# Will this change to a Trainium2 kernel pass its check?

The kernel runs 4 model parts in a row (eva02, gmlpl, whispd, pythia410) on the 8 cores of one Trainium2 chip. It is written with Tile and Bass and kept as a source tree under src/, which a build step joins into one file. The check builds it, runs it in the instruction-level simulator with the race detector on, and compares the outputs with a reference. The source before the change passes.

## The change

~~~diff
--- a/src/gmlpl/plan.py
+++ b/src/gmlpl/plan.py
@@ -34,9 +34,9 @@
         t, n = zone.take, len(c.WAVES[w])
         self.name, self.tiles, self.n = w, c.WAVES[w], n
         self.tokens = slice(self.tiles[0] * 128, self.tiles[-1] * 128 + 128)
-        self.part = t(f"g_part_{w}", [128, n, c.D])
         parts, width = range(c.PARTS[w]), c.D // c.PARTS[w]
         self.xn = [t(f"g_xn{i}_{w}", [c.OWN, width]) for i in parts]
+        self.part = t(f"g_part_{w}", [128, n, c.D])
         self.out = t(f"g_out_{w}", [c.OWN, c.D])
         self.ln = NormBuffers(zone, f"g_ln_{w}", c.OWN, c.D, k.power)
         self.rows = [t(f"g_rows{i}_{w}", [128, n, width]) for i in parts]
--- a/src/pythia410/cache.py
+++ b/src/pythia410/cache.py
@@ -22,8 +22,8 @@
             done.append(s.dve(nc.vector.tensor_copy(dst, ps)))
     s.keep(done, p.kt, *env.arena.homes(banks))
     return done
-def clear(env, p):
-    env.nc.gpsimd.memset(p.qd[:], 0.0)
+def clear(env, s, p):
+    s.keep(s.dve(env.nc.vector.memset(p.qd[:], 0.0)), p.qd)
 def tables(env, p):
     nc, n = env.nc, c.ROT
     both = [c.B, 2, 2, n]
--- a/src/schedule.py
+++ b/src/schedule.py
@@ -115,31 +115,31 @@
         m.gather(w.mix[:], STATS)
     down.rest(env.fill)
     enter = Enter(env, g, k, gb)
-    with meet(env, "a", gb.rows[0][:], w.pays[:]) as m:
+    with meet(env, "a", gb.rows[0][:], w.pays[:], eb.land[:, 2:3, :]) as m:
         norm = OwnNorm(env, gb)
         eva.finish(env, k, e, "b", 2, norm)
         whisp.cross_enter(env, k, w, lambda s: norm.apply(s, eb.out, None))
         m.gather(gb.xn[0][:], SPREAD, a=16)
         whisp.cross_attend(env, k, w)
         m.scatter(w.pay[:], "R (S a) n -> S a R n", a=wc.OWN)
+        m.scatter(eb.part[:, 2:3, :], a=16)
     wload.output_weights(env, w, stream, "co", after=w.mixt)
     pload.keys(env, q, stream, pcache.CHUNKS[3:])
     pload.down(env, q, stream, 1)
     pload.attention_weights(env, q, stream, after=w.pays)
-    with meet(env, "a", w.xn[:], gb.st_all[:], eb.land[:, 2:3, :]) as m:
+    with meet(env, "a", w.xn[:], gb.st_all[:]) as m:
         whisp.join(env, k, w, enter)
         m.gather(w.xn2[:], whisp.TO_ALL)
         m.gather(gb.st_rows[:], STATS)
-        m.scatter(eb.part[:, 2:3, :], a=16)
     pload.up(env, q, stream, after=w.xn)
     pload.values(env, q, stream, 1)
     pload.bias_rows(env, q, stream)
     gmlp.store(env, ga)
     eva.columns(env, k, q.cols)
-    pythia.turn_keys(env, k, q, pcache.CHUNKS[:3], warmers=3)
-    pcache.clear(env, q)
+    pythia.turn_keys(env, k, q, pcache.CHUNKS[:3])
+    eva.finish_rest(env, k, e, 1)
     with meet(env, "a", w.land[:, 0, :], w.y[:]) as m:
-        whisp.feed_forward(env, k, w)
+        whisp.feed_forward(env, k, w, lambda s: pcache.clear(env, s, q))
         m.scatter(w.pd[:], whisp.TO_OWNERS, a=wc.OWN)
         whisp.seed_finish(env, k, w)
         gmlp.norm_gate(env, k, g, "b")
@@ -147,7 +147,6 @@
         whisp.finish(env, k, w)
         m.gather(w.y2own[:], whisp.TO_ALL)
     pload.values(env, q, stream, 0, after=w.y)
-    eva.finish_rest(env, k, e, 1)
     pcache.tables(env, q)
     GmlpPieces(env, g, k, gb).output(env.fill)
     eva.pieces(env, 3)
--- a/src/whispd/steps.py
+++ b/src/whispd/steps.py
@@ -67,10 +67,10 @@
         other.out(s, 5, other.stats(s))
         s.keep(t, p.xn2)
         s.keep(low, a.pairs[0])
-def feed_forward(env, k, p, idle=0):
+def feed_forward(env, k, p, beside):
     with Section(env, "whisp_ffn") as s:
-        warm(env, s, k, idle)
         ready = turn(env, s, p, k, p.xn, p.ht, (4, 6), "g_m", "b_m", None)
+        beside(s)
         warm(env, s, k, 3)
         s.keep(s.now("pe"), p.xn)
         prime(env, s, k, Act.Gelu_apprx_tanh)
~~~

## Review

The change reorders a tile allocation, moves a scatter between meetings, moves a clear to another engine and moves finish_rest. In which order do the meetings in the first 80 lines of src/schedule.py stand before the change?

~~~text
$ cat -n src/schedule.py | sed -n '1,80p'
1	from concourse import mybir
2	from concourse.mybir import dt
3	from src.common.constants import Constants
4	from src.common.env import Env
5	from src.common.exchange import SPREAD, STATS, meet
6	from src.common.stream import Stream
7	from src.common.warm import Fill
8	from src.eva02 import config as ec
9	from src.eva02 import load as eload
10	from src.eva02 import steps as eva
11	from src.eva02.attention import Pipeline
12	from src.eva02.ffn import LastSlot, normalize
13	from src.eva02.pieces import Pieces as EvaPieces
14	from src.eva02.plan import Plan as EvaPlan
15	from src.gmlpl import config as gc
16	from src.gmlpl import load as gload
17	from src.gmlpl import steps as gmlp
18	from src.gmlpl.enter import OwnNorm
19	from src.gmlpl.output import own_rows
20	from src.gmlpl.pieces import Enter, Pieces as GmlpPieces
21	from src.gmlpl.plan import Plan as GmlpPlan
22	from src.pythia410 import cache as pcache
23	from src.pythia410 import config as pc
24	from src.pythia410 import load as pload
25	from src.pythia410 import steps as pythia
26	from src.pythia410.plan import Plan as PythiaPlan
27	from src.whispd import config as wc
28	from src.whispd import enter as wenter
29	from src.whispd import load as wload
30	from src.whispd import steps as whisp
31	from src.whispd.plan import Plan as WhispPlan
32	from src.whispd.source import Source
33	ZONES = (("const", 1792), ("front", 43520), ("main", 22528), ("wave_a", 33920), ("wave_b", 44288), ("side", 58496), ("link", 8192))
34	ORDERED = {mybir.EngineType.PE, mybir.EngineType.Activation, mybir.EngineType.DVE, mybir.EngineType.Pool}
35	TO_DRAM = "R (b a) d -> S b (R a) d"
36	def program(env, k, stream, e, g, w, q):
37	    ea, eb, ga, gb = e.w["a"], e.w["b"], g.w["a"], g.w["b"]
38	    pipe = Pipeline(env, e, k, 2)
39	    e.cols2.clear(env)
40	    w.cols.clear(env)
41	    eload.first(env, e, stream)
42	    wload.mask(env, w)
43	    eload.second(env, e, stream)
44	    wload.source(env, w, stream)
45	    eva.project(env, k, e, pipe)
46	    Source(env, w, k, env.fill)
47	    eload.third(env, e, stream)
48	    with meet(env, "a", ea.land[:]) as m:
49	        eva.attend(env, pipe, 4, turn_over=True)
50	        m.scatter(ea.part[:], a=16)
51	    gload.win(env, g, stream, after=ea.land)
52	    eva.columns(env, k, e.cols2, w.cols, warmers=5)
53	    k.select(env)
54	    with meet(env, "a", *[r[:] for r in ea.rows]) as m:
55	        eva.attend(env, pipe, 3)
56	        eva.own_rows(env, k, e, pipe)
57	        for part in ea.xn:
58	            m.gather(part[:], SPREAD, a=16)
59	    gload.rows(env, g, stream, after=ea.rows[-1])
60	    wload.attention_weights(env, w, stream)
61	    with meet(env, "b", eb.land[:]) as m:
62	        eva.attend(env, pipe)
63	        m.scatter(eb.part[:], a=16)
64	    with meet(env, "a", ea.st_all[:]) as m:
65	        eva.gate_and_sums(env, k, e, 2)
66	        m.gather(ea.st_rows[:], STATS)
67	    eva.low(env, e, "a")
68	    with meet(env, "b", eb.rows[0][:]) as m:
69	        eva.own_norm(env, k, e, "b", 2)
70	        m.gather(eb.xn[0][:], SPREAD, a=16)
71	    eva.pieces(env, 3, (7, 6, 0))
72	    gload.wout(env, g, stream, after=eb.rows[0])
73	    with meet(env, "a", ea.land[:]) as m:
74	        eva.down(env, k, e, "a")
75	        m.scatter(ea.part[:], a=16)
76	    eva.gate_and_seeds(env, k, e, 1)
77	    with meet(env, "a", *[r[:] for r in ga.rows], env.y0[0:2]) as m:
78	        eva.finish(env, k, e, "a", 1, OwnNorm(env, ga))
79	        for part in ga.xn:
80	            m.gather(part[:], SPREAD, a=16)
~~~

The change lies in the later lines of src/schedule.py. Where do the scatter of eb.part slot 2, finish_rest and pcache.clear stand there?

~~~text
$ cat -n src/schedule.py | sed -n '81,160p'
81	        m.gather(ea.out[:], TO_DRAM, a=16)
82	    last = LastSlot(env, e, k, eb, 0)
83	    with meet(env, "b", eb.st_all[:]) as m:
84	        eva.gate(env, k, e, "b", [1], (0, 2))
85	        eva.gate_last(env, last)
86	        gmlp.ahead(env, k, g)
87	        eva.finish_last(env, last)
88	        m.gather(eb.st_rows[:], STATS)
89	    with meet(env, "a", ga.st_all[:]) as m:
90	        gmlp.project_in(env, k, g, "a", main=False)
91	        m.gather(ga.st_rows[:], STATS)
92	    wenter.residual_rows(env, w)
93	    eva.store(env, ea)
94	    wload.ffn_weights(env, w, stream)
95	    wload.output_weights(env, w, stream, "o", after=ga.st_all)
96	    pload.down(env, q, stream, 0)
97	    gmlp.project_main(env, k, g, "a")
98	    eva.collect_hidden(env, k, e, "b")
99	    down = EvaPieces(env, e, k, eb)
100	    down.down(env.fill)
101	    with meet(env, "a", w.land[:, 0, :], ga.land[:], w.xb[:], env.y1[0:2], eb.land[:, 0:2, :], w.mg[:]) as m:
102	        gmlp.mix(env, k, g, lambda s: normalize(env, s, eb, None))
103	        m.scatter(g.part3[:], whisp.TO_OWNERS, a=wc.OWN)
104	        gmlp.partials(env, k, g)
105	        m.scatter(ga.part[:], a=16)
106	        whisp.enter_rows(env, k, w, g.bout, 1)
107	        m.gather(w.y1[:], whisp.TO_ALL)
108	        eva.pieces(env, 2, (7, 5))
109	        gmlp.finish(env, k, g, "a", ea.out, 1)
110	        m.gather(ga.out[:], TO_DRAM, a=16)
111	        pload.keys(env, q, stream, pcache.CHUNKS[:3], after=w.xb)
112	        whisp.self_norm(env, k, w)
113	        m.scatter(eb.part[:, 0:2, :], a=16)
114	        whisp.self_attend(env, k, w)
115	        m.gather(w.mix[:], STATS)
116	    down.rest(env.fill)
117	    enter = Enter(env, g, k, gb)
118	    with meet(env, "a", gb.rows[0][:], w.pays[:]) as m:
119	        norm = OwnNorm(env, gb)
120	        eva.finish(env, k, e, "b", 2, norm)
121	        whisp.cross_enter(env, k, w, lambda s: norm.apply(s, eb.out, None))
122	        m.gather(gb.xn[0][:], SPREAD, a=16)
123	        whisp.cross_attend(env, k, w)
124	        m.scatter(w.pay[:], "R (S a) n -> S a R n", a=wc.OWN)
125	    wload.output_weights(env, w, stream, "co", after=w.mixt)
126	    pload.keys(env, q, stream, pcache.CHUNKS[3:])
127	    pload.down(env, q, stream, 1)
128	    pload.attention_weights(env, q, stream, after=w.pays)
129	    with meet(env, "a", w.xn[:], gb.st_all[:], eb.land[:, 2:3, :]) as m:
130	        whisp.join(env, k, w, enter)
131	        m.gather(w.xn2[:], whisp.TO_ALL)
132	        m.gather(gb.st_rows[:], STATS)
133	        m.scatter(eb.part[:, 2:3, :], a=16)
134	    pload.up(env, q, stream, after=w.xn)
135	    pload.values(env, q, stream, 1)
136	    pload.bias_rows(env, q, stream)
137	    gmlp.store(env, ga)
138	    eva.columns(env, k, q.cols)
139	    pythia.turn_keys(env, k, q, pcache.CHUNKS[:3], warmers=3)
140	    pcache.clear(env, q)
141	    with meet(env, "a", w.land[:, 0, :], w.y[:]) as m:
142	        whisp.feed_forward(env, k, w)
143	        m.scatter(w.pd[:], whisp.TO_OWNERS, a=wc.OWN)
144	        whisp.seed_finish(env, k, w)
145	        gmlp.norm_gate(env, k, g, "b")
146	        pythia.turn_keys(env, k, q, pcache.CHUNKS[3:], (4, 5), (0, 1, 2))
147	        whisp.finish(env, k, w)
148	        m.gather(w.y2own[:], whisp.TO_ALL)
149	    pload.values(env, q, stream, 0, after=w.y)
150	    eva.finish_rest(env, k, e, 1)
151	    pcache.tables(env, q)
152	    GmlpPieces(env, g, k, gb).output(env.fill)
153	    eva.pieces(env, 3)
154	    with meet(env, "a", gb.land[:], env.y0[2:5], q.land[:, 0, :], env.y1[2:4], q.y[:]) as m:
155	        pythia.tokens(env, k, q, w.y)
156	        eva.pieces(env, len(env.fill.left))
157	        m.scatter(gb.part[:], a=16)
158	        m.gather(eb.out[:], TO_DRAM, a=16)
159	        whisp.store(env, w)
160	        eva.store(env, eb)
~~~

Those lines gave the order: eb.part slot 2 was scattered at line 133 after whisp.join, finish_rest stood at line 150 and pcache.clear at line 140. The diff moves g_part behind g_xn in src/gmlpl/plan.py. Which tiles are taken in that plan, and in which zone?

~~~text
$ cat -n src/gmlpl/plan.py | sed -n '1,49p'
1	from concourse import bass
2	from src.common.arena import F32
3	from src.common.columns import Columns
4	from src.common.norm import NormBuffers, STATS
5	from src.gmlpl import config as c
6	class Plan:
7	    def __init__(self, env, k):
8	        a, s = env.arena, env.src
9	        t = a["front"].take
10	        env.gmlp_weights = a["front"].at
11	        self.win = t("g_win", [128, c.KT, 2, c.CH])
12	        self.wout = t("g_wout", [128, c.CK, c.D])
13	        at = a["front"].at
14	        self.wpos = t("g_wpos", [128, c.TILES, c.TOKENS])
15	        env.gmlp_positions = at, a["front"].at
16	        self.wt = t("g_wt", [128, c.TILES, c.TOKENS])
17	        self.gs = t("g_gs", [128, c.CH])
18	        self.bs = t("g_bs", [128, c.CH])
19	        self.v = [t(f"g_v{i}", [128, c.CH]) for i in range(c.TILES)]
20	        t = a["link"].take
21	        self.bv = t("g_bv", [1, c.CH])
22	        self.bpos = t("g_bpos", [1, c.TOKENS])
23	        self.bout = t("g_bout", [1, c.D])
24	        me = env.rank_on(env.nc.sync)
25	        vec = [(n, s("gmlpl_" + n + "0"), 128) for n in ("g_a", "b_a")]
26	        vec += [("b_u", env.ins["gmlpl_b_in0"][bass.ds(me * c.CH, c.CH)], 128)]
27	        self.cols = Columns(env, a["link"], "g", 6, vec)
28	        for w in c.WAVES:
29	            a["wave_" + w].rewind()
30	        self.w = {w: Wave(env, a["wave_" + w], k, w) for w in c.WAVES}
31	        self.part3 = a["wave_a"].take("g_part3", [96, c.D])
32	class Wave:
33	    def __init__(self, env, zone, k, w):
34	        t, n = zone.take, len(c.WAVES[w])
35	        self.name, self.tiles, self.n = w, c.WAVES[w], n
36	        self.tokens = slice(self.tiles[0] * 128, self.tiles[-1] * 128 + 128)
37	        self.part = t(f"g_part_{w}", [128, n, c.D])
38	        parts, width = range(c.PARTS[w]), c.D // c.PARTS[w]
39	        self.xn = [t(f"g_xn{i}_{w}", [c.OWN, width]) for i in parts]
40	        self.out = t(f"g_out_{w}", [c.OWN, c.D])
41	        self.ln = NormBuffers(zone, f"g_ln_{w}", c.OWN, c.D, k.power)
42	        self.rows = [t(f"g_rows{i}_{w}", [128, n, width]) for i in parts]
43	        self.ht = t(f"g_ht_{w}", [128, c.KT, n * 128])
44	        self.land = t(f"g_land_{w}", [128, n, c.D])
45	        self.u = t(f"g_u_{w}", [128, c.CK, n * 128])
46	        self.vst = t(f"g_vst_{w}", [128, n, STATS], F32)
47	        self.st_rows = t(f"g_str_{w}", [n * STATS, 128], F32)
48	        self.st_all = t(f"g_sta_{w}", [n * STATS, 8, 128], F32)
49	        self.mv = t(f"g_mv_{w}", [128, n, 2], F32)
~~~

The diff moves finish_rest, a step of src/eva02/steps.py, and the scatter of eb.part, a tile of the eva02 plan. Which tiles does src/eva02/plan.py take, in which zones and with which sizes?

~~~text
$ cat -n src/eva02/plan.py | sed -n '1,67p'
1	from src.common.arena import F32
2	from src.common.columns import Columns
3	from src.common.norm import NormBuffers, STATS
4	from src.eva02 import config as c
5	class Plan:
6	    def __init__(self, env, k):
7	        a, s = env.arena, env.src
8	        t = a["front"].take
9	        self.x = [t(f"e_x{i}", [128, c.D]) for i in range(c.SLOTS)]
10	        self.xn = [t(f"e_xn{i}", [128, c.D]) for i in range(c.SLOTS)]
11	        self.ht = t("e_ht", [128, c.KT, c.TOKENS])
12	        self.wk, self.wq, self.wv = (t(f"e_w{n}", [128, c.KT, c.COLS]) for n in "kqv")
13	        self.cs = t("e_cs", [128, 2, c.SLOTS, 32])
14	        self.csx = t("e_csx", [128, 2, c.SLOTS, 128])
15	        self.ga16 = t("e_ga16", [128, 2, c.KT])
16	        self.ga = t("e_ga", [128, 2, c.KT], F32)
17	        self.raw = t("e_rawk", [128, c.TOKENS])
18	        self.ln1 = [NormBuffers(a["front"], f"e_ln1_{i}", 128, c.D, k.power) for i in range(c.SLOTS)]
19	        self.turnsin = [t("e_turnsin0", [128, c.TOKENS])]
20	        a["front"].rewind()
21	        self.wgu = t("e_wgu", [128, c.KT, 2, c.FF])
22	        self.wdown = t("e_wdown", [c.FFW, c.FFK, c.D])
23	        t = a["main"].take
24	        self.brow = [None, t("e_brow1", [1, c.D])]
25	        self.bgu = t("e_bgu", [1, 2, c.FF])
26	        self.silu = [t(f"e_silu{i}", [128, c.FF]) for i in range(2)]
27	        vec = [(n, s("eva02_" + n), 128) for n in ("g_m", "b_m")] + [(n, s("eva02_" + n), c.FFW) for n in ("g_hid", "b_hid")]
28	        self.cols2 = Columns(env, a["main"], "e2", 6, vec)
29	        env.main_free = a["main"].at
30	        self.brow[0] = t("e_brow0", [1, c.D])
31	        self.cos = t("e_cos", [128, c.TOKENS])
32	        self.sin = t("e_sin", [128, c.TOKENS])
33	        self.rot = t("e_rot", [128, 128])
34	        self.turnsin.append(t("e_turnsin1", [128, 384]))
35	        self.bq8 = t("e_bq8", [128, 1], F32)
36	        self.kk = t("e_kk", [128, c.TOKENS])
37	        self.v = t("e_v", [128, c.SLOTS, c.COLS])
38	        self.neg = [t(f"e_neg{i}", [128, 1], F32) for i in range(2)]
39	        self.sum = [t(f"e_sum{i}", [128, 1], F32) for i in range(2)]
40	        self.p = [t(f"e_p{i}", [128, c.TOKENS]) for i in range(2)]
41	        self.pt = [t(f"e_pt{i}", [128, c.TOKENS]) for i in range(2)]
42	        self.wo = t("e_wo", [128, c.D])
43	        self.w = {w: Wave(env, a["wave_" + w], k, w) for w in c.WAVES}
44	        self.cols = Columns(env, a["main"], "e", 6, [(n, s("eva02_" + n), 128) for n in ("b_q", "b_k", "b_v")])
45	class Wave:
46	    def __init__(self, env, zone, k, w):
47	        t, n, own = zone.take, len(c.WAVES[w]), c.own_rows(w)
48	        self.name, self.slots, self.own, self.n = w, c.WAVES[w], own, n
49	        self.land = t(f"e_land_{w}", [128, n, c.D])
50	        parts, width = range(c.PARTS[w]), c.D // c.PARTS[w]
51	        self.rows = [t(f"e_rows{i}_{w}", [128, n, width]) for i in parts]
52	        self.ht = t(f"e_ht2_{w}", [128, c.KT, n * 128])
53	        self.part = t(f"e_part_{w}", [128, n, c.D])
54	        self.raw = t(f"e_raw_{w}", [128, n * 128])
55	        self.q = t(f"e_q_{w}", [128, n * 128])
56	        self.mixt = t(f"e_mixt_{w}", [128, n * 128])
57	        self.xo = t(f"e_xo_{w}", [own, c.D])
58	        self.x1 = t(f"e_x1_{w}", [own, c.D], F32)
59	        self.xn = [t(f"e_xn2{i}_{w}", [own, width]) for i in parts]
60	        self.ln = NormBuffers(zone, f"e_ln2_{w}", own, c.D, k.power)
61	        self.hid = t(f"e_hid_{w}", [128, n, c.FF])
62	        self.hst = t(f"e_hst_{w}", [128, n, STATS], F32)
63	        self.st_rows = t(f"e_str_{w}", [n * STATS, 128], F32)
64	        self.st_all = t(f"e_sta_{w}", [n * STATS, 8, 128], F32)
65	        self.mv = t(f"e_mv_{w}", [128, n, 2], F32)
66	        self.hidt = t(f"e_hidt_{w}", [c.FFW, c.FFK, n * 128])
67	        self.out = env.arena["link"].take(f"e_out_{w}", [own, c.D])
~~~

The diff moves the clear of p.qd, a tile of the pythia410 plan. Where does src/pythia410/plan.py place qd, and which tiles lie around it?

~~~text
$ cat -n src/pythia410/plan.py | sed -n '1,62p'
1	from src.common.arena import F32
2	from src.common.columns import Columns
3	from src.common.norm import NormBuffers
4	from src.pythia410 import config as c
5	class Plan:
6	    def __init__(self, env, k):
7	        a, s = env.arena, env.src
8	        zone = a["wave_a"]
9	        zone.rewind()
10	        self.kt = zone.take("p_kt", [128, c.B, c.KEYS])
11	        self.kc = [zone.take(f"p_kc{i}", [128, c.CHUNK, c.COLS]) for i in range(c.B // c.CHUNK)]
12	        assert zone.at <= env.block_diagonal
13	        zone.rewind(env.block_diagonal)
14	        self.qd = zone.take("p_qd", [128, c.B, 2 * c.B])
15	        a["front"].rewind()
16	        self.vc = [a["front"].take(f"p_vc{i}", [128, n, c.COLS]) for i, n in enumerate(c.SPLIT)]
17	        self.wdown = [None, a["front"].take("p_wdown1", [128, c.FK, c.D // 2])]
18	        assert a["front"].at <= env.gmlp_weights
19	        a["front"].rewind(env.gmlp_positions[0])
20	        self.wdown[0] = a["front"].take("p_wdown0", [128, c.FK, c.D // 2])
21	        assert a["front"].at <= env.gmlp_positions[1]
22	        zone = a["side"]
23	        zone.rewind()
24	        t = zone.take
25	        self.wqkv = t("p_wqkv", [128, c.KT, 3, c.COLS])
26	        self.wo = t("p_wo", [128, c.D])
27	        self.bqkv = t("p_bqkv", [1, 3, c.COLS])
28	        self.cs = t("p_cs", [c.B, 2, c.ROT])
29	        self.tab = t("p_tab", [c.B, 2, 4, c.ROT])
30	        self.ha = t("p_ha", [128, c.KT, c.B])
31	        self.hm = t("p_hm", [128, c.KT, c.B])
32	        vec = [(n, s("pythia410_" + n), 128) for n in ("g_a", "b_a", "g_m", "b_m", "b_up")]
33	        self.cols = Columns(env, zone, "p", 6, vec)
34	        assert zone.at <= env.whisp_kept
35	        zone.rewind(env.whisp_source[0])
36	        self.brow = [t(f"p_brow{i}", [1, c.D]) for i in range(2)]
37	        assert zone.at <= env.whisp_source[1]
38	        zone.rewind(env.whisp_outputs)
39	        self.wup = t("p_wup", [128, c.KT, c.FF])
40	        self.hid = t("p_hid", [128, c.FK, c.B])
41	        zone = a["main"]
42	        zone.rewind(env.main_free)
43	        t = zone.take
44	        self.part = t("p_part", [c.B, c.D])
45	        self.land = t("p_land", [c.B, 1, c.D])
46	        assert zone.at <= env.whisp_y[0]
47	        zone.rewind(env.whisp_y[1])
48	        self.x = t("p_x", [c.B, c.D])
49	        self.xn = t("p_xn", [c.B, c.D])
50	        self.ln = NormBuffers(zone, "p_ln", c.B, c.D, k.power)
51	        self.rt = t("p_rt", [c.B, 4, 4, c.ROT], F32)
52	        self.qkv = t("p_qkv", [c.B, 3, c.COLS])
53	        self.vt = t("p_vt", [128, c.B])
54	        self.neg = t("p_neg", [2 * c.B, 1], F32)
55	        self.sum = t("p_sum", [2 * c.B, 1], F32)
56	        self.p = t("p_p", [2 * c.B, c.KEYS])
57	        self.pt = t("p_pt", [128, 2 * c.B])
58	        self.pn = t("p_pn", [1, 2 * c.B])
59	        self.new = t("p_new", [128, c.B], F32)
60	        self.mixt = t("p_mixt", [128, c.B])
61	        self.yown = t("p_yown", [c.OWN, c.D])
62	        self.y = t("p_y", [c.B, c.D])
~~~

finish_rest is defined in the eva steps; which tiles and sections do finish and finish_rest use there?

~~~text
$ cat -n src/eva02/steps.py | sed -n '80,158p'
80	    ready = None
81	    if 0 in slots:
82	        ready = turn_slots(env, s, k, w.rows, w.ht, (4, 5, 6), p.cols2, "g_m", "b_m", (1, 3, 5), g.block, extra=extra)
83	        s.keep(ready[-3:], pairs[2], pairs[3])
84	        s.keep(ready, p.cols2.cols)
85	    else:
86	        for kt in range(c.KT):
87	            g.block(kt)
88	    for i in slots:
89	        st = g.activate(i)
90	    if beside:
91	        beside()
92	    if w.n - 1 in slots:
93	        t = shared_stats.turn_out(env, s, k, w.hst, w.st_rows, 6, st, ready)
94	        s.keep(t, pairs[3])
95	def gate(env, k, p, wave, slots, pair_of):
96	    with Section(env, f"eva_gate_{wave}") as s:
97	        gate_slots(env, s, k, p, p.w[wave], slots, pair_of)
98	def gate_and_seeds(env, k, p, pair):
99	    with Section(env, "eva_gate_b") as s:
100	        gate_slots(env, s, k, p, p.w["b"], [0], extra=lambda: own.seed_ffn(env, s, p, k, p.w["a"], pair, True))
101	def gate_last(env, last):
102	    with Section(env, "eva_gate_last") as s:
103	        last.start(s)
104	        env.rank_on(env.nc.vector)
105	def finish_last(env, last):
106	    with Section(env, "eva_gate_out") as s:
107	        last.finish(s)
108	def gate_and_sums(env, k, p, pair):
109	    w = p.w["b"]
110	    with Section(env, "eva_gate_a") as s:
111	        def seeds():
112	            own.seed_attention(env, s, p, k, w, pair)
113	            warm(env, s, k, 4)
114	        gate_slots(env, s, k, p, p.w["a"], range(2), beside=seeds)
115	        s.keep(own.sum_attention(env, s, k, w, pair), env.arena.pairs[pair])
116	def down(env, k, p, wave, slots=None, idle=0):
117	    w, pairs = p.w[wave], env.arena.pairs
118	    slots = range(w.n) if slots is None else slots
119	    with Section(env, f"eva_down_{wave}") as s:
120	        warm(env, s, k, idle)
121	        ready = None
122	        if 0 in slots:
123	            ps_done, mv = shared_stats.collect(env, s, k, w.st_all, w.mv, w.n, 6, c.EPS)
124	            s.keep(ps_done, pairs[3])
125	            env.fill.put(s, 2)
126	            ready = ffn.norm_hidden(env, s, p, k, w, mv, (4, 5, 6), ps_done)
127	            s.keep(s.now("act"), p.cols2.cols)
128	        used = {}
129	        for i in slots:
130	            used[i] = ffn.down_slot(env, s, p, w, i, i % 2, ready, used.get(i - 2))
131	def collect_hidden(env, k, p, wave):
132	    w = p.w[wave]
133	    with Section(env, f"eva_norm_{wave}") as s:
134	        done, mv = shared_stats.collect(env, s, k, w.st_all, w.mv, w.n, 6, c.EPS)
135	        s.keep(done, env.arena.pairs[3])
136	        s.keep(mv, w.mv)
137	        env.fill.put(s, 1)
138	        warm(env, s, k, 2)
139	def finish(env, k, p, wave, pair, norm, idle=0):
140	    w = p.w[wave]
141	    with Section(env, f"eva_out_{wave}") as s:
142	        warm(env, s, k, idle)
143	        if wave == "a":
144	            ps, ticks = own.sum_ffn(env, s, k, w, pair)
145	            done = own.copy_out(env, s, w, ps, norm.stats(s, ps, ticks, env.arena.pairs[pair]), pair)
146	            norm.apply(s, w.out, done)
147	        else:
148	            own.seed_ffn(env, s, p, k, w, pair, False)
149	            ps, ticks = own.sum_ffn(env, s, k, w, pair)
150	            done = own.add_residual(env, s, w, ps, ticks)
151	            norm.stats(s, [w.out[:, ps.cols(h)] for h in range(2)], [done, None], w.out)
152	def finish_rest(env, k, p, pair):
153	    with Section(env, "eva_out_rest") as s:
154	        own.rest(env, s, p, k, p.w["b"], pair)
155	def store(env, w):
156	    for i in w.slots:
157	        t = c.ORDER[i]
158	        env.nc.sync.dma_start(out=env.outs[0][t * 128:(t + 1) * 128, :], in_=env.y0[i])
~~~

The diff changes feed_forward in src/whispd/steps.py so that it clears qd inside the section after turn. What stands in the sections of that file, and which ticks are kept?

~~~text
$ cat -n src/whispd/steps.py | sed -n '1,80p'
1	from concourse.mybir import ActivationFunctionType as Act
2	from src.common.norm import row_norm
3	from src.common.own import Halves, add_rows, copy_halves, seed_rows
4	from src.common.section import Section
5	from src.common.warm import prime, warm
6	from src.whispd import config as c
7	from src.whispd import cross_attention, enter, ffn, self_attention
8	from src.whispd.block import back, heads_t, low_part, norm_sum, turn
9	TO_OWNERS = "R (S a) n -> S (R a) n"
10	TO_ALL = "R a n -> S (R a) n"
11	def enter_rows(env, k, p, bias, pair, idle=0):
12	    with Section(env, "whisp_enter") as s:
13	        warm(env, s, k, idle)
14	        enter.own_rows(env, s, p, k, bias, pair)
15	def self_norm(env, k, p):
16	    with Section(env, "whisp_norm") as s:
17	        t = row_norm(env, s, [p.ln[0]], [(p.xb[:], p.xn[:], None)], c.EPS)
18	        s.keep(t, p.xb, p.xn)
19	        env.fill.put(s, len(env.fill.left), (7, 5))
20	def self_attend(env, k, p):
21	    with Section(env, "whisp_self") as s:
22	        ready = turn(env, s, p, k, p.xn, p.ht, (4, 6), "g_a", "b_a", None)
23	        warm(env, s, k, 2)
24	        s.keep(ready, p.xn)
25	        prime(env, s, k, Act.Exp)
26	        got = self_attention.project(env, s, p, k, ready)
27	        self_attention.attend(env, s, p, k, *got)
28	def cross_enter(env, k, p, beside):
29	    with Section(env, "whisp_cross_in") as s:
30	        seed_rows(env, s, Halves(env.arena, 0, c.T, 384), [(k.ones[:, :c.T], p.brow[0]), (k.ident[:c.T, :c.T], p.xb)])
31	        warm(env, s, k, 3)
32	        s.keep(self_attention.turn_mix(env, s, p, k, 5), p.mixt)
33	        s.keep(s.now("pe"), p.brow[0], p.xb, k.ones, env.arena.pairs[0])
34	        beside(s)
35	def cross_attend(env, k, p):
36	    a = env.arena
37	    with Section(env, "whisp_cross") as s:
38	        ps = Halves(a, 0, c.T, 384)
39	        ticks = back(env, s, ps, p.mixt, p.wo, None)
40	        s.keep(ticks[-1], p.mixt, p.wo)
41	        t = norm_sum(env, s, p.ln[1], ps, ticks, p.hi, p.xn)
42	        env.fill.put(s, 2, (7, 5))
43	        ready = turn(env, s, p, k, p.xn, p.ht, (4, 6), "g_c", "b_c", t)
44	        low = low_part(env, s, ps, p.hi, p.lo)
45	        s.keep(ready, p.xn)
46	        prime(env, s, k, Act.Exp)
47	        qs, = heads_t(env, s, p, p.ht, ready, (p.q, p.wcq, (2, 3), "b_cq", 0.125, None))
48	        s.keep(s.now("pe"), p.wcq, p.ht)
49	        cross_attention.attend(env, s, p, k, [qs, low, ready])
50	def join(env, k, p, other):
51	    a = env.arena
52	    with Section(env, "whisp_join") as s:
53	        prime(env, s, k, Act.Exp)
54	        env.fill.put(s, 2, (7, 6))
55	        ps = Halves(a, 0, c.OWN, 384)
56	        mine = k.own[c.OWN][:]
57	        seed_rows(env, s, ps, [(k.ones[:, :c.OWN], p.brow[1]), (mine, p.hi), (mine, p.lo)])
58	        def beside():
59	            prime(env, s, k, Act.Gelu_apprx_tanh)
60	            env.fill.put(s, 2, (7, 6))
61	        u = cross_attention.weigh(env, s, p, 4, cross_attention.join(env, s, p, k, beside))
62	        ticks = back(env, s, ps, p.cmixt, p.wco, u)
63	        s.keep(ticks[-1], p.cmixt, p.wco, p.brow[1], p.hi, p.lo, k.own[c.OWN], k.ones)
64	        t = norm_sum(env, s, p.ln[2], ps, ticks, p.oh, p.xn2)
65	        env.fill.put(s, len(env.fill.left), (6, 7))
66	        low = low_part(env, s, ps, p.oh, p.ol)
67	        other.out(s, 5, other.stats(s))
68	        s.keep(t, p.xn2)
69	        s.keep(low, a.pairs[0])
70	def feed_forward(env, k, p, idle=0):
71	    with Section(env, "whisp_ffn") as s:
72	        warm(env, s, k, idle)
73	        ready = turn(env, s, p, k, p.xn, p.ht, (4, 6), "g_m", "b_m", None)
74	        warm(env, s, k, 3)
75	        s.keep(s.now("pe"), p.xn)
76	        prime(env, s, k, Act.Gelu_apprx_tanh)
77	        hid = ffn.up(env, s, p, (0, 1, 2), ready)
78	        warm(env, s, k, 2)
79	        ffn.down_partial(env, s, p, 2, hid, ready)
80	        s.keep(hid, env.arena.pairs[0], env.arena.pairs[1])
~~~

The schedule calls EvaPieces.down, rest and eva.pieces before and after the moved scatter of eb.part slot 2. Which instructions of src/eva02/pieces.py write eb.part?

~~~text
$ cat -n src/eva02/pieces.py | sed -n '1,39p'
1	from concourse.mybir import ActivationFunctionType as Act
2	from src.common.section import wait
3	from src.eva02 import config as c
4	class Pieces:
5	    def __init__(self, env, p, k, w):
6	        self.env, self.nc, self.p, self.k, self.w = env, env.nc, p, k, w
7	    def down(self, fill):
8	        for j in range(c.FFK):
9	            fill.add(lambda s, bank, j=j: self.turn_hidden(s, bank, j))
10	        for i in range(self.w.n - 1):
11	            for h in range(2):
12	                fill.add(lambda s, bank, i=i, h=h: self.down_half(s, bank, i, h), needs=i + h == 0)
13	    def rest(self, fill):
14	        for h in range(2):
15	            fill.add(lambda s, bank, h=h: self.down_half(s, bank, self.w.n - 1, h))
16	    def turn_hidden(self, s, bank, j):
17	        nc, p, w = self.nc, self.p, self.w
18	        ps = self.env.arena.bank16(bank, w.n * 128, c.FFW)
19	        for i in range(w.n):
20	            tr = nc.tensor.transpose(ps[:, i * 128:(i + 1) * 128], w.hid[:, i, j * c.FFW:(j + 1) * c.FFW], self.k.ident[:])
21	        t = s.pe(tr)
22	        yield
23	        wait(nc.scalar, t)
24	        u = s.act(nc.scalar.activation(out=w.hidt[:, j, :], in_=ps, func=Act.Identity, scale=p.cols2("g_hid", j), bias=p.cols2("b_hid", j)))
25	        s.keep(t, w.hid, self.k.ident)
26	        s.keep(u, w.hidt, p.cols2.cols)
27	        return u
28	    def down_half(self, s, bank, i, h):
29	        nc, p, w, cols = self.nc, self.p, self.w, slice(h * 512, (h + 1) * 512)
30	        ps = self.env.arena.bank(bank)
31	        for j in range(c.FFK):
32	            mm = nc.tensor.matmul(ps, lhsT=w.hidt[:, j, i * 128:(i + 1) * 128], rhs=p.wdown[:, j, cols], start=j == 0, stop=j == c.FFK - 1)
33	        t = s.pe(mm)
34	        yield
35	        wait(nc.scalar, t)
36	        u = s.act(nc.scalar.copy(w.part[:, i, cols], ps))
37	        s.keep(t, w.hidt, p.wdown)
38	        s.keep(u, w.part)
39	        return u
~~~

The plans showed gb in zone wave_b over eb, since GmlpPlan rewinds the waves. The offsets need the constants of the config files. Which values do they have, and how many SLOTS and WAVES has eva02?

~~~text
$ grep -rnE '^(D|B|T|KT|KEYS|CHUNK|CHUNKS|COLS|OWN|SLOTS|WAVES|PARTS|FF|FFW|FFK|TOKENS|SPLIT|KEY|S|LEAD|HEADS|ORDER)( =|, )|def own_rows|    return sum|WAVES\[w\]' src
src/gmlpl/config.py:2:D = 768
src/gmlpl/config.py:3:KT = D // 128
src/gmlpl/config.py:8:TOKENS = 128 * TILES
src/gmlpl/config.py:10:WAVES = {"a": (0, 1), "b": (2, 3)}
src/gmlpl/config.py:11:OWN = 32
src/gmlpl/config.py:12:PARTS = {"a": 2, "b": 1}
src/gmlpl/output.py:22:def own_rows(env, s, p, k, w, x, pair):
src/gmlpl/plan.py:34:        t, n = zone.take, len(c.WAVES[w])
src/gmlpl/plan.py:35:        self.name, self.tiles, self.n = w, c.WAVES[w], n
src/whispd/config.py:3:D = 768
src/whispd/config.py:4:KT = D // 128
src/whispd/config.py:5:T = 96
src/whispd/config.py:7:OWN = 12
src/whispd/config.py:8:HEADS = 3
src/whispd/config.py:10:COLS = HEADS * HD
src/whispd/config.py:14:FF = 384
src/whispd/enter.py:8:def own_rows(env, s, p, k, bias, pair):
src/pythia410/config.py:2:D = 1024
src/pythia410/config.py:3:KT = D // 128
src/pythia410/config.py:4:B = 48
src/pythia410/config.py:5:OWN = 6
src/pythia410/config.py:7:COLS = 128
src/pythia410/config.py:9:KEYS = PAST + 1
src/pythia410/config.py:10:FF = 512
src/pythia410/config.py:14:CHUNK = 8
src/pythia410/config.py:15:SPLIT = (40, 8)
src/pythia410/cache.py:4:CHUNKS = range(c.B // c.CHUNK)
src/eva02/config.py:1:ORDER = (1, 2, 3, 4, 0)
src/eva02/config.py:2:SLOTS = len(ORDER)
src/eva02/config.py:3:TOKENS = 128 * SLOTS
src/eva02/config.py:4:D = 1024
src/eva02/config.py:5:KT = D // 128
src/eva02/config.py:6:HEADS = 2
src/eva02/config.py:8:COLS = HEADS * HD
src/eva02/config.py:9:FF = 336
src/eva02/config.py:10:FFK, FFW = 3, 112
src/eva02/config.py:12:PARTS = {"a": 2, "b": 1}
src/eva02/config.py:13:WAVES = {"a": (0, 1), "b": (2, 3, 4)}
src/eva02/config.py:22:def own_rows(wave):
src/eva02/plan.py:47:        t, n, own = zone.take, len(c.WAVES[w]), c.own_rows(w)
(42 lines in all)
~~~

The eva steps showed that finish_rest calls own.rest, and the schedule passes it pair 1. Which rows, PSUM pair and tiles does own.rest read and write, and which waits and keeps does it set?

~~~text
$ cat -n src/eva02/own.py | sed -n '1,64p'
1	from concourse.mybir import AluOpType as Alu
2	from src.common.arena import BF16
3	from src.common.norm import row_apply_parts, row_stats
4	from src.common.own import Halves, add_rows, seed_rows
5	from src.common.section import wait
6	from src.eva02 import config as c
7	def high(x):
8	    return x[:].bitcast(BF16)[:, 1::2]
9	def seed_attention(env, s, p, k, w, pair):
10	    t = seed_rows(env, s, Halves(env.arena, pair, w.own, 512), [(k.ones[:, :w.own], p.brow[0]), (k.ident[:w.own, :w.own], w.xo)])
11	    s.keep(t, w.xo, p.brow[0], k.ident, k.ones)
12	def sum_attention(env, s, k, w, pair):
13	    ticks = add_rows(env, s, k, Halves(env.arena, pair, w.own, 512), w.land, w.n, 16)
14	    s.keep(ticks[-1], w.land, k.picks[16][0])
15	    return ticks
16	def norm_attention(env, s, k, w, pair, ticks, pipe=None):
17	    nc = env.nc
18	    ps = Halves(env.arena, pair, w.own, 512)
19	    t = row_stats(env, s, w.ln, [(ps[h], ticks[h]) for h in range(2)], c.EPS)
20	    if pipe:
21	        pipe.maximum(pipe.round + 1)
22	    for h in range(2):
23	        wait(nc.scalar, w.ln.read[h])
24	        copied = s.act(nc.scalar.copy(w.x1[:, ps.cols(h)], ps[h]))
25	    if pipe:
26	        env.fill.put(s, 2, (7, 4))
27	        pipe.exponential(pipe.round + 1)
28	        pipe.ahead = True
29	    done = row_apply_parts(env, s, w.ln, w.xn, w.x1, [t, copied])
30	    s.keep(copied, env.arena.pairs[pair])
31	    s.keep(done, w.x1)
32	def low(env, s, w):
33	    t = s.pool(env.nc.gpsimd.tensor_tensor(out=w.xo[:], in0=w.x1[:], in1=high(w.x1), op=Alu.subtract))
34	    s.keep(t, w.x1, w.xo)
35	def seed_ffn(env, s, p, k, w, pair, whole):
36	    eye = k.ident[:32, :32]
37	    seeds = [(k.ones[:, :32], p.brow[1])] + [(eye, high(w.x1)), (eye, w.xo)] * whole
38	    t = seed_rows(env, s, Halves(env.arena, pair, 32, 512), seeds)
39	    s.keep(t, p.brow[1], k.ones, env.arena.pairs[pair])
40	    if whole:
41	        s.keep(t, w.x1, w.xo, k.ident)
42	def sum_ffn(env, s, k, w, pair):
43	    ps = Halves(env.arena, pair, 32, 512)
44	    ticks = add_rows(env, s, k, ps, w.land, 2, 16)
45	    s.keep(ticks[-1], w.land, k.picks[16][0])
46	    return ps, ticks
47	def add_residual(env, s, w, ps, ticks, rows=slice(0, 32)):
48	    for h in range(2):
49	        wait(env.nc.vector, ticks[h])
50	        t = s.dve(env.nc.vector.tensor_tensor(out=w.out[rows, ps.cols(h)], in0=ps[h], in1=w.x1[rows, ps.cols(h)], op=Alu.add))
51	    s.keep(t, w.out, w.x1, ps.home)
52	    return t
53	def rest(env, s, p, k, w, pair):
54	    ps = Halves(env.arena, pair, 16, 512)
55	    seed_rows(env, s, ps, [(k.ones[:, :16], p.brow[1])])
56	    ticks = add_rows(env, s, k, ps, w.land[:, 2:3, :], 1, 16)
57	    s.keep(ticks[-1], w.land, k.picks[16][0], p.brow[1], k.ones)
58	    add_residual(env, s, w, ps, ticks, slice(32, 48))
59	def copy_out(env, s, w, ps, ready, pair):
60	    for h in range(2):
61	        wait(env.nc.scalar, ready[h])
62	        copied = s.act(env.nc.scalar.copy(w.out[:, ps.cols(h)], ps[h]))
63	    s.keep(copied, w.out, env.arena.pairs[pair])
64	    return copied
~~~

With D 768 in gmlpl and 1024 in eva02, gb.xn0 would now take bytes 0 to 1536 of wave_b and eb.land slot 2 bytes 4096 to 6144. The qd tile starts at env.block_diagonal in wave_a. Which whisp tiles does src/whispd/plan.py take on the qd bytes?

~~~text
$ cat -n src/whispd/plan.py | sed -n '78,87p'
78	        zone = env.arena["wave_a"]
79	        t, start = zone.take, env.block_diagonal
80	        zone.rewind(start)
81	        self.mg = t("w_mg", [c.HALF, 8, c.COLS])
82	        zone.rewind(start)
83	        self.cp = [t(f"w_cp{h}", [c.T, c.SRC]) for h in range(3)]
84	        self.cpt = [t(f"w_cpt{h}", [128, c.ST, c.T]) for h in range(2)]
85	        zone.rewind(start)
86	        self.share = t("w_share", [c.OWN, 24, c.OWN])
87	        zone.rewind(start)
~~~

The plan lines put w_mg, the w_cp and w_cpt tiles and w_share on the qd bytes, and the whisp steps call attend, join and weigh of cross_attention. Which ticks does src/whispd/cross_attention.py keep for pays and share before whisp_ffn clears qd on DVE?

~~~text
$ cat -n src/whispd/cross_attention.py | sed -n '12,85p'
12	    wait(nc.tensor, queries)
13	    for h in range(c.HEADS):
14	        g, r = c.head_rows(h)
15	        for i in range(2):
16	            mm = nc.tensor.matmul(a.pair(h, 384, c.T)[:, i, :], lhsT=p.q[g][r:r + 64, :], rhs=p.ckt[g][r:r + 64, i * 384:(i + 1) * 384], start=True, stop=True)
17	        scored.append(s.pe(mm))
18	    env.fill.put(s, 1, hold=True)
19	    for h in range(c.HEADS):
20	        ps = a.pair(h, 384, c.T)
21	        wait(nc.vector, scored[h])
22	        top = s.dve(nc.vector.tensor_reduce(out=stats[:, h:h + 1], in_=ps, axis=AX.XY, op=Alu.max, negate=True))
23	        wait(nc.scalar, top)
24	        expd.append(s.act(nc.scalar.activation(out=p.cp[h][:].rearrange("p (i n) -> p i n", i=2), in_=ps, func=Act.Exp, bias=stats[:, h:h + 1], accum_out=stats[:, 3 + h:4 + h])))
25	    env.fill.settle(s)
26	    def turn(h):
27	        pt = a.bank16(2 * h, c.ST * c.T).rearrange("p (s t) -> p s t", s=c.ST)
28	        wait(nc.tensor, expd[h])
29	        for i in range(c.ST):
30	            tr = nc.tensor.transpose(pt[:, i, :], p.cp[h][:, i * 128:(i + 1) * 128], k.ident[:c.T, :c.T])
31	        turned.append(s.pe(tr))
32	        wait(nc.vector, turned[h], valued[h - 2] if h > 1 else None)
33	        copied.append(s.dve(nc.vector.tensor_copy(p.cpt[h % 2][:], pt)))
34	    def values(h):
35	        wait(nc.tensor, copied[h])
36	        for i in range(c.ST):
37	            mm = nc.tensor.matmul(out[:, h, :], lhsT=p.cpt[h % 2][:, i, :], rhs=p.cv[:, i, h * 64:(h + 1) * 64], start=i == 0, stop=i == c.ST - 1)
38	        valued.append(s.pe(mm))
39	    turn(0), turn(1), values(0), turn(2), values(1), values(2)
40	    wait(nc.vector, expd)
41	    r = s.dve(nc.vector.reciprocal(p.sum[:], stats[:, 3:6]))
42	    wait(nc.vector, r, valued[-1])
43	    done = s.dve(nc.vector.tensor_tensor(out=p.pay[:, :c.COLS // 2].bitcast(BF16).rearrange("p (h e) -> p h e", h=c.HEADS), in0=out, in1=p.sum[:].unsqueeze(2).to_broadcast([c.T, c.HEADS, 64]), op=Alu.mult))
44	    s.keep(valued[-1], *p.q, *p.ckt, p.cv, *p.cp, *p.cpt, k.ident)
45	    s.keep(done, p.pay, p.sum, *a.pairs[:4])
46	    return done
47	def join(env, s, p, k, beside):
48	    nc = env.nc
49	    stats = p.pays[:, :, c.COLS // 2:].rearrange("p (i j) s -> p i j s", i=2)
50	    neg, tot = stats[:, :, :, 0:3], stats[:, :, :, 3:6]
51	    view = lambda i, n: p.fm[:, i, :n * 12].rearrange("p (i j s) -> p i j s", i=n, j=4)
52	    low, w, den = view(0, 1), view(1, 2), view(2, 1)
53	    both = [c.OWN, 2, 4, 3]
54	    def dve(inst):
55	        t = s.dve(inst)
56	        wait(nc.vector, t)
57	        return t
58	    dve(nc.vector.tensor_tensor(out=low, in0=neg[:, 0:1], in1=neg[:, 1:2], op=Alu.min))
59	    t = dve(nc.vector.tensor_tensor(out=w, in0=low.to_broadcast(both), in1=neg, op=Alu.subtract))
60	    wait(nc.scalar, t)
61	    wait(nc.vector, s.act(nc.scalar.activation(out=p.fm[:, 1, :], in_=p.fm[:, 1, :], func=Act.Exp)))
62	    beside()
63	    dve(nc.vector.tensor_tensor(out=w, in0=w, in1=tot, op=Alu.mult))
64	    dve(nc.vector.tensor_tensor(out=den, in0=w[:, 0:1], in1=w[:, 1:2], op=Alu.add))
65	    dve(nc.vector.reciprocal(p.fm[:, 3, :12], p.fm[:, 2, :12]))
66	    dve(nc.vector.tensor_tensor(out=w, in0=w, in1=view(3, 1).to_broadcast(both), op=Alu.mult))
67	    shape = [c.OWN, 24, c.OWN]
68	    done = s.dve(nc.vector.tensor_tensor(out=p.share[:], in0=k.ident[:c.OWN, :c.OWN].unsqueeze(1).to_broadcast(shape), in1=p.fm[:, 1, :].unsqueeze(2).to_broadcast(shape), op=Alu.mult))
69	    s.keep(done, p.fm, k.ident)
70	    return done
71	def weigh(env, s, p, bank, ready):
72	    nc = env.nc
73	    ps = env.arena.bank(bank, c.KT * c.OWN).rearrange("p (k t) -> p k t", k=c.KT)
74	    wait(nc.tensor, ready)
75	    for n in range(12):
76	        kt, rows = n // 2, slice(64 * (n % 2), 64 * (n % 2) + 64)
77	        for i in range(2):
78	            heads = p.pays[:, 4 * i + n // 3, :c.COLS // 2].bitcast(BF16)
79	            mm = nc.tensor.matmul(ps[rows, kt, :], lhsT=heads[:, (n % 3) * 64:(n % 3 + 1) * 64], rhs=p.share[:, 12 * i + n, :], start=i == 0, stop=i == 1)
80	    t = s.pe(mm)
81	    wait(nc.vector, t)
82	    u = s.dve(nc.vector.tensor_copy(p.cmixt[:], ps))
83	    s.keep(t, p.pays, p.share)
84	    s.keep(u, *env.arena.homes([bank]))
85	    return u
~~~

cross_attention.py line 83 keeps w_share and pays until PE has read them. Does the changed kernel pass the check?

## Verdict

1. The change scatters eb.part slot 2 one meeting earlier, runs finish_rest before whisp_ffn, clears qd on DVE inside whisp_ffn and puts g_xn ahead of g_part.
2. Landing bytes: eb.land slot 2 is 4096 to 6144 of wave_b. The old gb.xn0 (3072 to 4608) would collide with it; the new one (0 to 1536) does not. gb.part is now 1536 to 4608; the gmlp output pieces are added after finish_rest, and rest keeps eb.land until PE has read it.
3. Source: down.rest queues both halves of slot 2; the put of 2 in cross_attend (steps.py line 42) likely emits them, and down_half keeps w.part, so the later scatter waits.
4. qd shares bytes with mg, cp, cpt and share. Lines 44 and 83 of cross_attention.py keep cp, cpt and share. The clear is kept on the DVE line.
5. finish_rest uses pair 1, kept through ps.home; its data was sent before join, so no cycle appears.
6. The heaviest open risk is the read of eb.land slots 0 and 1 in a meeting that declares slot 2; the bytes differ, so it likely comes out harmless.

Forecast: passes.

## The check

~~~text
tile_stack_eva02_gmlpl_whispd_pythia410.py: 50 modules, 2734 lines
Relative error of output 0 in the simulator: 5.331e-03
Relative error of output 1 in the simulator: 6.434e-03
Relative error of output 2 in the simulator: 7.831e-03
Relative error of output 3 in the simulator: 8.292e-03
1 passed
~~~

## What the pass rests on

The check passed with all four outputs close to the reference, which does not say why. The scatter of eb.part slot 2 seems to depend on the place where the two halves are emitted. Which lines of src/eva02 put, hold or settle pieces of the fill?

~~~text
$ grep -rnE 'fill\.' src/eva02
src/eva02/steps.py:57:            env.fill.put(s, n, banks)
src/eva02/steps.py:125:            env.fill.put(s, 2)
src/eva02/steps.py:137:        env.fill.put(s, 1)
src/eva02/own.py:26:        env.fill.put(s, 2, (7, 4))
src/eva02/attention.py:65:        if u % 3 == 0 or self.env.fill.left:
src/eva02/attention.py:92:            self.env.fill.urge(self.rows.pop(0))
src/eva02/attention.py:122:            self.env.fill.put(self.s) or warm(self.env, self.s, self.k, self.warmers)
src/eva02/attention.py:131:        self.env.fill.put(self.s)
src/eva02/attention.py:136:        self.env.fill.put(self.s, 2, (7, 6))
src/eva02/attention.py:145:        self.env.fill.put(self.s, len(self.env.fill.first), (7, 6, 1, 0))
src/eva02/pieces.py:9:            fill.add(lambda s, bank, j=j: self.turn_hidden(s, bank, j))
src/eva02/pieces.py:12:                fill.add(lambda s, bank, i=i, h=h: self.down_half(s, bank, i, h), needs=i + h == 0)
src/eva02/pieces.py:15:            fill.add(lambda s, bank, h=h: self.down_half(s, bank, self.w.n - 1, h))
~~~

The passing check did not show whether a piece is emitted between down.rest and whisp_cross. OwnNorm runs inside eva_out_b and whisp_cross_in. What do stats and apply in src/gmlpl/enter.py emit, and do they put any piece?

~~~text
$ cat -n src/gmlpl/enter.py | sed -n '1,13p'
1	from src.common.norm import row_apply_parts, row_stats
2	from src.gmlpl import config as c
3	class OwnNorm:
4	    def __init__(self, env, w):
5	        self.env, self.w = env, w
6	    def stats(self, s, sums, ticks, home):
7	        sums = [(sums[0][:c.OWN], ticks[0]), (sums[1][:c.OWN, :c.D - 512], ticks[1])]
8	        self.section, self.ready = s, row_stats(self.env, s, self.w.ln, sums, c.EPS)
9	        s.keep(self.w.ln.read, home)
10	        return self.w.ln.read
11	    def apply(self, s, x, ready):
12	        ready = [self.ready, ready] if s is self.section else None
13	        s.keep(row_apply_parts(self.env, s, self.w.ln, self.w.xn, x[:c.OWN], ready), x)
~~~

Which lines of src/common put or settle pieces, and does seed_rows or add_rows there emit any?

~~~text
$ grep -rnE 'fill|def (seed_rows|add_rows|copy_halves)' src/common
src/common/section.py:38:            self.env.fill.settle(self)
src/common/constants.py:14:        nc.gpsimd.affine_select(out=self.ident32[:], in_=self.ident32[:], pattern=[[-1, 128]], compare_op=Alu.is_equal, fill=0.0, base=0, channel_multiplier=1)
src/common/own.py:13:def seed_rows(env, s, ps, seeds):
src/common/own.py:18:def add_rows(env, s, k, ps, land, n, a):
src/common/own.py:26:def copy_halves(env, s, ps, ticks, out):
~~~

Neither OwnNorm nor the helpers of src/common put a piece, and finish of wave b has no put. whisp_cross_in also runs self_attention.turn_mix. Which lines of src/whispd put, hold or settle pieces, and is one in self_attention.py?

~~~text
$ grep -rnE 'fill\.' src/whispd
src/whispd/source.py:8:            fill.add(lambda s, bank, kt=kt: self.turn(s, bank, kt))
src/whispd/source.py:10:            fill.add(lambda s, bank, g=g, halves=halves: self.keys(s, bank, g, halves), needs=halves == (0,))
src/whispd/source.py:12:            fill.add(lambda s, bank, i=i: self.values(s, bank, i))
src/whispd/steps.py:19:        env.fill.put(s, len(env.fill.left), (7, 5))
src/whispd/steps.py:42:        env.fill.put(s, 2, (7, 5))
src/whispd/steps.py:54:        env.fill.put(s, 2, (7, 6))
src/whispd/steps.py:60:            env.fill.put(s, 2, (7, 6))
src/whispd/steps.py:65:        env.fill.put(s, len(env.fill.left), (6, 7))
src/whispd/cross_attention.py:18:    env.fill.put(s, 1, hold=True)
src/whispd/cross_attention.py:25:    env.fill.settle(s)
~~~

That list showed no put in self_attention.py; after down.rest the first put is in cross_attend at line 42 of src/whispd/steps.py, so the two halves of eb.part slot 2 are emitted in whisp_cross. Does the kernel fail when the scatter is traced ahead of that section?

The moved scatter is safe because it is traced after whisp.cross_attend, whose put of two pieces emits both halves of down_half for slot 2 and so writes eb.part slot 2. With the scatter moved ahead of cross_attend and its landing place listed ahead of w.pays, the send likely reads what the attention of wave b left in eb.part, and the pieces then wait for the send. finish_rest should add old attention partial sums in place of the FFN sums, so output 0 should be wrong.

~~~diff
--- a/src/schedule.py
+++ b/src/schedule.py
@@ -115,14 +115,14 @@
         m.gather(w.mix[:], STATS)
     down.rest(env.fill)
     enter = Enter(env, g, k, gb)
-    with meet(env, "a", gb.rows[0][:], w.pays[:], eb.land[:, 2:3, :]) as m:
+    with meet(env, "a", gb.rows[0][:], eb.land[:, 2:3, :], w.pays[:]) as m:
         norm = OwnNorm(env, gb)
         eva.finish(env, k, e, "b", 2, norm)
         whisp.cross_enter(env, k, w, lambda s: norm.apply(s, eb.out, None))
         m.gather(gb.xn[0][:], SPREAD, a=16)
+        m.scatter(eb.part[:, 2:3, :], a=16)
         whisp.cross_attend(env, k, w)
         m.scatter(w.pay[:], "R (S a) n -> S a R n", a=wc.OWN)
-        m.scatter(eb.part[:, 2:3, :], a=16)
     wload.output_weights(env, w, stream, "co", after=w.mixt)
     pload.keys(env, q, stream, pcache.CHUNKS[3:])
     pload.down(env, q, stream, 1)
~~~

Wrong values: the build and the run should finish without a race or deadlock, and output 0 should be outside the tolerance, since its slot 2 of wave b likely gets stale sums. Outputs 1 to 3 should stay right.

~~~text
tile_stack_eva02_gmlpl_whispd_pythia410.py: 50 modules, 2734 lines
Relative error of output 0 in the simulator: 3.287e-01
Relative error of output 1 in the simulator: 6.434e-03
Relative error of output 2 in the simulator: 7.831e-03
Relative error of output 3 in the simulator: 8.292e-03
E   AssertionError: relative error 3.286505e-01 > 2e-2 in output 0
E   assert 0.3286504939941156 < 0.02
1 failed
~~~

## Why

In src/schedule.py the changed kernel traces the scatter of eb.part slot 2 after whisp.cross_attend, and the check passed. The two down_half pieces queued by down.rest write that slot, and the put of two at line 42 of src/whispd/steps.py emits them inside whisp_cross. With the scatter traced ahead of cross_attend, and eb.land listed before w.pays to match, the relative error of output 0 rose from 5.331e-03 to 3.287e-01, while the other three stayed the same; the slot likely still held attention partials. The runs do not isolate the new places of g_xn and g_part, the clear of qd on DVE or the earlier finish_rest.

In these runs, output 0 held where the scatter of eb.part slot 2 was traced after the section that emits its two pieces, and failed where it was traced before.

Read before the verdict: src/schedule.py:1-80, src/schedule.py:81-160, src/gmlpl/plan.py:1-49, src/eva02/plan.py:1-67, src/pythia410/plan.py:1-62, src/eva02/steps.py:80-158, src/whispd/steps.py:1-80, src/eva02/pieces.py:1-39, src/eva02/own.py:1-64, src/whispd/plan.py:78-87, src/whispd/cross_attention.py:12-85.
